# Will this change to a Trainium2 kernel pass its check?

The kernel runs 3 model parts in a row (dino, conformer, roberta) on the 8 cores of one Trainium2 chip. It is written with Tile and Bass and kept as a source tree under src/, which a build step joins into one file. The check builds it, runs it in the instruction-level simulator with the race detector on, and compares the outputs with a reference. The source before the change passes.

## The change

~~~diff
--- a/src/dino/plan.py
+++ b/src/dino/plan.py
@@ -54,7 +54,6 @@
         self.vec = ColumnVectors(self.nc, "dino", {name: rows_of(ins[name]) for name in WIDE})
         self.vec_load = self.vec.load(keep)
         bias_row.on_act = True
-        self.first_loads = bias_row
         ahead = (*first, ln1, bias_row, self.raw_q, self.prog.rank_load())
         self.stream.plan(*ahead, x[1], self.raw_k, *x[2:], self.raw_v, self.vec_load)
     def plan_late_loads(self):
--- a/src/dino/start.py
+++ b/src/dino/start.py
@@ -32,7 +32,7 @@
     def begin(self):
         k, nc = self.k, self.k.nc
         nc.scalar.preload_act_table_set("natural_log_exp_and_others")
-        k.stream.upto(k.first_loads)
+        k.stream.upto(k.x_loads[1])
         k.consts.first()
         k.consts.epsilon(EPS)
         make_guard_constants(k)
@@ -40,9 +40,8 @@
         store_gain(k)
         self.chunks = [Chunk(k, c, self.lease, self.turn_ps) for c in range(NC)]
         first = self.chunks[0]
-        k.stream.upto(k.x_loads[1], behind=first.count(range(0, 1)))
-        first.count(range(1, 2))
-        k.stream.upto(k.x_loads[2], behind=first.count(range(2, 3)))
+        k.stream.upto(k.x_loads[2], behind=first.count(range(0, 1)))
+        first.count(range(1, 3))
         first.scale()
         first.normalize()
         scale_weights(k, COL_Q01, raw(k.raw_q), HD, range(Q_EARLY), nc.vector)
~~~

## Review

The diff drops first_loads from src/dino/plan.py and changes the arguments of stream.upto in src/dino/start.py. This grep asks where first_loads, x_loads, upto and the behind argument are defined and used across src/.

~~~text
$ grep -rnE 'first_loads|x_loads|upto\(|behind' src
src/dino/start.py:35:        k.stream.upto(k.first_loads)
src/dino/start.py:43:        k.stream.upto(k.x_loads[1], behind=first.count(range(0, 1)))
src/dino/start.py:45:        k.stream.upto(k.x_loads[2], behind=first.count(range(2, 3)))
src/dino/start.py:56:        k.stream.upto(k.raw_v, behind=scaled)
src/dino/start.py:98:        k.stream.upto(k.vec_load)
src/dino/start.py:124:        k.stream.upto(k.w_o[2], behind=k.chunk_stored, depth=EASY)
src/dino/start.py:125:        k.stream.upto(k.gate[0], depth=STEADY)
src/dino/start.py:126:        k.stream.upto(k.gate[1], depth=BRISK)
src/dino/ln2.py:79:    k.stream.upto(k.up[1], behind=k.got_all, depth=EASY)
src/dino/ln2.py:92:    k.stream.upto(k.gate[2], behind=k.ln2_done, depth=EASY)
src/dino/ln2.py:93:    k.stream.upto(k.up[2], depth=STEADY)
src/dino/ln2.py:94:    k.stream.upto(k.up[3], depth=BRISK)
src/dino/ln2.py:98:    k.stream.upto(k.w_down.loads[5], depth=BRISK)
src/dino/plan.py:48:        x = self.x_loads = [None, *(load for (load,) in x)]
src/dino/plan.py:57:        self.first_loads = bias_row
src/dino/gate_up.py:60:            k.stream.upto(k.w_down)
src/schedule.py:49:        self.stream.upto(self.conformer.f1up, depth=BRISK)
src/schedule.py:50:        self.stream.upto(self.conformer.last_vector, depth=EASY)
src/schedule.py:79:            self.stream.upto(self.roberta.w[0, "w_q"], depth=EASY)
src/schedule.py:82:            self.stream.upto(self.roberta.w[0, "w_v"], depth=EASY)
src/common/stream.py:61:    def upto(self, weight, behind=None, depth=RING):
src/common/stream.py:62:        self._run(self.todo.index(weight.loads[-1]) + 1, behind, depth)
src/common/stream.py:63:    def run_kib(self, kib, behind=None, depth=RING):
src/common/stream.py:68:        self._run(n, behind, depth)
src/common/stream.py:69:    def _run(self, n, behind, depth):
src/common/stream.py:71:            self._issue(self.todo.pop(0), self.held if behind is None else behind, depth)
src/common/stream.py:72:            behind = self.held = None
src/common/stream.py:73:    def _issue(self, load, behind, depth):
src/common/stream.py:79:        if behind is not None:
src/common/stream.py:80:            follow(self.tc, section, behind, "the stream moves on behind this")
src/roberta/steps.py:32:            return k.stream.run_kib(kib, behind=k.last_pe, depth=depth)
src/conformer/mlp_1.py:16:        c.stream.upto(c.wo.loads[3], behind=own_turn.moments.last, depth=STEADY)
src/conformer/mlp_1.py:60:        c.stream.upto(c.wo, depth=STEADY)
src/conformer/mlp_2.py:18:        c.stream.upto(c.f2down, behind=mlp.silu(0, own), depth=STEADY)
src/conformer/conv.py:72:        c.stream.upto(c.f2up, behind=place_halo(c, 3, u, nc.vector.tensor_copy), depth=STEADY)
src/conformer/attention.py:171:            c.stream.upto(c.wp1.loads[6], behind=first, depth=EASY)
src/conformer/attention.py:174:        c.stream.upto(c.wp2, behind=last, depth=STEADY)
~~~

The grep placed x_loads at src/dino/plan.py:48, first_loads at line 57, and upto at src/common/stream.py:61-62, which indexes todo by weight.loads[-1]. This read asks what x_loads holds and in which order the first loads are planned.

~~~text
$ cat -n src/dino/plan.py | sed -n '1,75p'
1	import concourse.bass as bass
2	from src.common.arena import Area
3	from src.common.names import BF16, CORES, F32, P
4	from src.common.program import Layer
5	from src.common.stream import Load, Weight, fill, weight
6	from src.common.vectors import ColumnVectors, lone_row, rows_of
7	from src.dino.config import CHUNKS, COL_V, D, E, FH, FT, G, H, HD, KH, KN, KT, NC, NT, T, TG, TL
8	AREAS = (
9	    Area("keep", 13, whole=True),
10	    Area("x_in", 23),
11	    Area("ln1", 14),
12	    Area("attention", 74),
13	    Area("exps", 12),
14	    Area("exact", 22),
15	    Area("mlp", 48),
16	    Area("ln2", 6),
17	    Area("gates", 4, bufs=3),
18	    Area("down", 1, bufs=3),
19	    Area("turned_ps", banks=2),
20	    Area("qk_ps", banks=6, bufs=2),
21	    Area("attention_ps", banks=8),
22	    Area("mlp_ps", banks=8),
23	    Area("down_ps", banks=5, bufs=5),
24	    Area("rows_ps", banks=2, bufs=2),
25	)
26	FC = 512
27	NFC = FH // FC
28	FPC = FC // P
29	DR = 4
30	VW = E + 2
31	OUT_CHUNKS = ((0, 2, 0), (0, 2, 1), (2, 2, 0), (2, 2, 1), (4, 2, 0), (4, 2, 1))
32	WIDE = ("b_o", "ls_a", "g_m", "b_m", "b_down", "ls_m", "b_gate", "b_up")
33	class Dino(Layer):
34	    def __init__(self, prog, ins, out):
35	        super().__init__(prog, "dino", AREAS, ins, out)
36	        self.plan_loads()
37	    def plan_loads(self):
38	        x_in, ins, keep = self.areas["x_in"], self.ins, self.areas["keep"]
39	        packed = lambda name: weight(f"dino_{name}", ins[name], KT, packed=True)
40	        self.raw_q, self.raw_k, self.raw_v = packed("w_q"), packed("w_k"), packed("w_v")
41	        widths = [D // 3 if c == 0 else D for c in range(NC)]
42	        tiles = lambda c, w: [x_in.tile([P, w], BF16, f"xt{c}_{lo}") for lo in range(0, D, w)]
43	        self.xt = [tiles(c, w) for c, w in enumerate(widths)]
44	        def chunk(c, i, n):
45	            loads = [(j, slice(j * widths[c], (j + 1) * widths[c]), t) for j, t in enumerate(self.xt[c])]
46	            return [fill(f"dino_x{c}_{j}", t, (t[0:n], ins["x"][i : i + n, cols])) for j, cols, t in loads]
47	        first, *x = [chunk(c, i, n) for c, (i, n) in enumerate(CHUNKS)]
48	        x = self.x_loads = [None, *(load for (load,) in x)]
49	        self.ln1 = x_in.tile([P, 2, KT], BF16, "ln1")
50	        vectors = [ins[name][:].rearrange("(p j) -> p j", j=KT) for name in ("g_a", "b_a")]
51	        ln1 = fill("ln1", self.ln1, *((self.ln1[:, i, :], src) for i, src in enumerate(vectors)))
52	        row = lambda name: ins[name][:]
53	        self.bias_row, bias_row = lone_row("bias_row", x_in, [row("b_q"), row("b_k"), row("b_v")], HD)
54	        self.vec = ColumnVectors(self.nc, "dino", {name: rows_of(ins[name]) for name in WIDE})
55	        self.vec_load = self.vec.load(keep)
56	        bias_row.on_act = True
57	        self.first_loads = bias_row
58	        ahead = (*first, ln1, bias_row, self.raw_q, self.prog.rank_load())
59	        self.stream.plan(*ahead, x[1], self.raw_k, *x[2:], self.raw_v, self.vec_load)
60	    def plan_late_loads(self):
61	        rank = self.prog.rank
62	        self.w_o = self._w_o()
63	        self.w_down = self._w_down(self.nc.sync.snap(rank % 2))
64	        self.gate, self.up = ([self._gate_up(name, c) for c in range(NFC)] for name in ("w_gate", "w_up"))
65	        rows = self.ins["x"][bass.ds(rank // 2 * TL, TL), :].rearrange("(g p) d -> p g d", g=G)
66	        own_x = fill("own_x", self.own_x, (self.own_x[:], rows))
67	        scale = fill("ls_row", self.ls_row, (self.ls_row[:], self.ins["ls_a"][:].partition_broadcast(P)))
68	        pairs = [w for pair in zip(self.gate, self.up) for w in pair]
69	        self.stream.plan(own_x, scale, *self.w_o, *pairs, self.w_down)
70	    def _gate_up(self, name, c):
71	        return weight(f"dino_{name}{c}", self.ins[name][:, c * FC : (c + 1) * FC], 3)
72	    def _w_o(self):
73	        w = self.ins["w_o"]
74	        third = w[:, :].rearrange("(m two s) n -> two s m n", s=HD, two=2)[:, P:HD]
75	        def thirds(m):
~~~

Lines 57-59 of plan.py put raw_q and rank_load between bias_row and x[1], so the changed first upto also issues raw_q, rank_load and x[1] with no behind. This read asks how stream.py places, issues and orders a load.

~~~text
$ cat -n src/common/stream.py | sed -n '1,80p'
1	from src.common.names import BF16, P, bytes_of
2	from src.common.order import follow
3	RING = 6
4	EASY, STEADY, BRISK = 2, 3, 5
5	class Load:
6	    def __init__(self, name, shape, copies, tile=None):
7	        self.name, self.shape, self.copies, self.tile = name, list(shape), copies, tile
8	        self.kib = shape[0] * bytes_of(shape, BF16) // 1024
9	        self.at, self.loads, self.on_act = None, [self], False
10	    def place(self, sbuf):
11	        if self.tile is None:
12	            self.sbuf, self.at = sbuf, sbuf.take(bytes_of(self.shape, BF16), self.name, high=True)
13	            self.tile = sbuf.place(self.at, self.shape, BF16, self.name)
14	        return self.copies(self.tile)
15	    def end(self):
16	        self.sbuf.give(self.at)
17	        self.at = None
18	def fill(name, tile, *copies, on_act=False):
19	    load = Load(name, tile.shape, lambda t: copies, tile)
20	    load.on_act = on_act
21	    return load
22	class Weight:
23	    def __init__(self, name, loads, per, reads=0):
24	        self.name, self.loads, self.per = name, loads, per
25	        self.reads = [reads] * len(loads)
26	    def __call__(self, k, lo=0, n=None):
27	        i, j = divmod(k, self.per)
28	        load = self.loads[i]
29	        if load.at is None:
30	            raise ValueError(f"{load.name} is used before its load or after its end")
31	        part = load.tile[:, j, lo : lo + n if n else load.shape[2]]
32	        if self.reads[i]:
33	            self.reads[i] -= 1
34	            if self.reads[i] == 0:
35	                load.end()
36	        return part
37	    def tiles(self):
38	        return [load.tile for load in self.loads]
39	    def end(self):
40	        for load in self.loads:
41	            load.end()
42	def weight(name, src, per, packed=False, reads=0):
43	    rows, cols = src.shape
44	    order = "(p k) n -> p k n" if packed else "(k p) n -> p k n"
45	    loads = []
46	    for i in range(rows // (per * P)):
47	        part = src[i * per * P : (i + 1) * per * P, :].rearrange(order, p=P)
48	        loads.append(Load(f"{name}_{i}", [P, per, cols], lambda t, part=part: [(t[:], part)]))
49	    return Weight(name, loads, per, reads)
50	class Stream:
51	    def __init__(self, tc, sbuf):
52	        self.tc, self.nc, self.sbuf = tc, tc.nc, sbuf
53	        self.sems = [tc.alloc_semaphore(f"stream{i}") for i in range(RING)]
54	        self.todo, self.sections = [], []
55	        self.held = None
56	    def plan(self, *weights):
57	        for w in weights:
58	            self.todo += w.loads
59	    def hold(self, inst):
60	        self.held = inst
61	    def upto(self, weight, behind=None, depth=RING):
62	        self._run(self.todo.index(weight.loads[-1]) + 1, behind, depth)
63	    def run_kib(self, kib, behind=None, depth=RING):
64	        n = 0
65	        while kib > 0:
66	            kib -= self.todo[n].kib
67	            n += 1
68	        self._run(n, behind, depth)
69	    def _run(self, n, behind, depth):
70	        for _ in range(n):
71	            self._issue(self.todo.pop(0), self.held if behind is None else behind, depth)
72	            behind = self.held = None
73	    def _issue(self, load, behind, depth):
74	        sem = self.sems[len(self.sections) % RING]
75	        copies = load.place(self.sbuf)
76	        with self.tc.tile_critical(name=load.name, done={(sem, 16 * len(copies)): [load.tile]}) as section:
77	            for dst, src in copies:
78	                (self.nc.scalar if load.on_act else self.nc.sync).dma_start(out=dst, in_=src).then_inc(sem, 16)
79	        if behind is not None:
80	            follow(self.tc, section, behind, "the stream moves on behind this")
~~~

The same grep showed start.py lines 35, 43, 45 and 56 among the callers of upto, and the diff alters lines 35 and 43-45. This read asks what begin does between those calls and who reads the loaded tiles first.

~~~text
$ cat -n src/dino/start.py | sed -n '1,75p'
1	from src.common.names import ALU, BF16, F32, P, spread_inner
2	from src.common.stream import BRISK, EASY, STEADY
3	from src.dino.config import (
4	    BIAS_K01, BIAS_Q01, BIAS_QK2, BIAS_V01, BIAS_V2, COL_K01, COL_Q01, COL_QK2, COL_V, E, EPS, HD, KT, NC, T,
5	)
6	from src.dino.guard import Judge, make_guard_constants, squares
7	from src.dino.ln1 import Chunk, store_gain
8	from src.dino.projections import EarlyV, Projection, finish_bias, project, project_bias, raw, scale_weights, swap_head2
9	WARM = 24
10	WARM_BEHIND_TURN, WARM_BEHIND_FIRST = 4, 6
11	Q_EARLY, Q_ON_ACT = 5, 3
12	V_FIRST = 3
13	def ln1_and_qk(k):
14	    with (
15	        k.areas["ln1"] as lease,
16	        k.areas["turned_ps"] as turn_ps,
17	        k.areas["qk_ps"] as qk_ps,
18	    ):
19	        sq = {n: lease.tile([P, T], BF16, f"sq_{n}") for n in ("q01", "k01", "qk2")}
20	        stage = Start(k, lease, turn_ps, qk_ps, sq)
21	        stage.begin()
22	        stage.chunks_and_projections()
23	        stage.judge()
24	    k.areas["x_in"].end()
25	class Start:
26	    def __init__(self, k, lease, turn_ps, qk_ps, sq):
27	        self.k, self.lease, self.turn_ps, self.qk_ps, self.sq = k, lease, turn_ps, qk_ps, sq
28	    def acc(self, name):
29	        return self.qk_ps.tile([P, 512], F32, name)
30	    def project(self, c, peer, *what):
31	        project(self.k, self.qk_ps, c, peer, *what)
32	    def begin(self):
33	        k, nc = self.k, self.k.nc
34	        nc.scalar.preload_act_table_set("natural_log_exp_and_others")
35	        k.stream.upto(k.first_loads)
36	        k.consts.first()
37	        k.consts.epsilon(EPS)
38	        make_guard_constants(k)
39	        k.prog.warm(WARM, self.acc("q01")[:])
40	        store_gain(k)
41	        self.chunks = [Chunk(k, c, self.lease, self.turn_ps) for c in range(NC)]
42	        first = self.chunks[0]
43	        k.stream.upto(k.x_loads[1], behind=first.count(range(0, 1)))
44	        first.count(range(1, 2))
45	        k.stream.upto(k.x_loads[2], behind=first.count(range(2, 3)))
46	        first.scale()
47	        first.normalize()
48	        scale_weights(k, COL_Q01, raw(k.raw_q), HD, range(Q_EARLY), nc.vector)
49	        first.turn()
50	        k.prog.warm(WARM_BEHIND_TURN, self.acc("k01")[:])
51	        first.store(0, on_act=True)
52	        first.store(1, on_act=False)
53	        first.send()
54	        scaled = scale_weights(k, COL_Q01, raw(k.raw_q), HD, range(Q_EARLY, KT - Q_ON_ACT), nc.vector)
55	        scale_weights(k, COL_Q01, raw(k.raw_q), HD, range(KT - Q_ON_ACT, KT), nc.scalar)
56	        k.stream.upto(k.raw_v, behind=scaled)
57	        k.prog.read_rank()
58	    def chunks_and_projections(self):
59	        k, nc, chunks = self.k, self.k.nc, self.chunks
60	        raw_q, raw_k = raw(k.raw_q), raw(k.raw_k)
61	        own_bias = lambda i, a, b: k.bias_row[:, i, a:b]
62	        k.bias_ps = self.acc("qk2")
63	        project_bias(k, BIAS_Q01, 0, raw_q[:, :, 0:P], own_bias(0, 0, P))
64	        q_first = Projection(k, "q01", 0, False, self.qk_ps)
65	        project_bias(k, BIAS_QK2, 0, raw_q[:, :, P:HD], own_bias(0, P, HD))
66	        k.prog.warm(WARM_BEHIND_FIRST, self.acc("k01")[:])
67	        chunks[1].count()
68	        chunks[1].scale()
69	        scale_weights(k, COL_K01, raw_k, P, range(8, KT), nc.vector)
70	        chunks[1].normalize()
71	        scale_weights(k, COL_K01, raw_k, P, range(0, 8), nc.scalar)
72	        project_bias(k, BIAS_K01, 0, raw_k[:, :, 0:P], own_bias(1, 0, P))
73	        project_bias(k, BIAS_QK2, E, raw_k[:, :, P:HD], own_bias(1, P, HD))
74	        finish_bias(k, BIAS_Q01, BIAS_QK2 + 1)
75	        chunks[1].turn()
~~~

stream.py lines 73-80 take a semaphore from a ring of six, put on_act loads on scalar and others on sync, and call follow only when behind is given. This read asks how the rest of _issue orders the reuse of a ring semaphore.

~~~text
$ cat -n src/common/stream.py | sed -n '70,110p'
70	        for _ in range(n):
71	            self._issue(self.todo.pop(0), self.held if behind is None else behind, depth)
72	            behind = self.held = None
73	    def _issue(self, load, behind, depth):
74	        sem = self.sems[len(self.sections) % RING]
75	        copies = load.place(self.sbuf)
76	        with self.tc.tile_critical(name=load.name, done={(sem, 16 * len(copies)): [load.tile]}) as section:
77	            for dst, src in copies:
78	                (self.nc.scalar if load.on_act else self.nc.sync).dma_start(out=dst, in_=src).then_inc(sem, 16)
79	        if behind is not None:
80	            follow(self.tc, section, behind, "the stream moves on behind this")
81	        if depth < RING and len(self.sections) >= depth:
82	            follow(self.tc, section, self.sections[-depth], "leave room for instructions and exchanges")
83	        self.sections.append(section)
~~~

start.py line 7 imports Chunk and store_gain from src/dino/ln1.py, lines 40-45 use them, and the diff merges two count calls into count(range(1, 3)). This read asks what count reads, writes and returns.

~~~text
$ cat -n src/dino/ln1.py | sed -n '1,70p'
1	from src.common.names import BF16, P
2	from src.common.norm import EXP, Moments
3	from src.common.turns import Turn
4	from src.dino.config import CHUNKS, D, EPS, KT
5	from src.dino.traffic import to_pair
6	HALF = KT // 2
7	class Chunk:
8	    def __init__(self, k, c, lease, banks):
9	        self.k, self.c, self.n = k, c, CHUNKS[c][1]
10	        self.norm = Moments(k.prog, lease, 3, EPS, self.n)
11	        rows = lease.tile([P, D], BF16, "rows", bufs=2)
12	        bank_of = lambda n: banks.tile([P, 8 * P], BF16, f"turned{len(self.banks)}")
13	        self.turns = Turn(k.prog, rows, self.norm, bank_of, features=lambda j: slice(j, D, KT))
14	    def count(self, pieces=range(3)):
15	        xs = [t[0 : self.n, lo : lo + 512] for t in self.k.xt[self.c] for lo in range(0, t.shape[1], 512)]
16	        for i in pieces:
17	            last = self.norm.count(xs[i])
18	        if 2 in pieces:
19	            self.norm.aggregate()
20	        return last
21	    def scale(self):
22	        self.norm.invert(EXP)
23	    def normalize(self):
24	        for i, t in enumerate(self.k.xt[self.c]):
25	            w = t.shape[1]
26	            last = self.turns.normalize(slice(i * w, (i + 1) * w), t[0 : self.n])
27	        return last
28	    def turn(self):
29	        self.banks = []
30	        for half in range(2):
31	            self.banks.append(self.turns.turn(range(half * HALF, (half + 1) * HALF)))
32	    def store(self, half, on_act):
33	        to = self.k.h_own[self.c][:, half * HALF : (half + 1) * HALF]
34	        self.k.chunk_stored = self.turns.read_bank(self.banks[half], to, on_act)
35	    def send(self):
36	        k, c = self.k, self.c
37	        to_pair(k, f"h{c}", (k.h_peer[c][:], k.h_own[c][:]))
38	def store_gain(k):
39	    k.nc.gpsimd.tensor_copy(k.ga[:], k.ln1[:, 0, :])
~~~

Chunk.count returns what its last norm.count returned, aggregating after it only with piece 2. Open hazards are an early reuse of stream semaphores, a lost behind for raw_q, an earlier behind for raw_k, and memory taken earlier. The question here is how the library treats done in tile_critical.

~~~text
$ grep -rnE 'tile_critical|done=|done:|\bdone\b.*sem|sem.*\bdone\b' lib/concourse
(library or docs, not printed)
~~~

The grep pointed to lib/concourse/tile_rust.pyi lines 849-854, where tile_critical takes done as a map from a semaphore and a count to tiles; its treatment was not shown. This read asks what that page states about reuse of a semaphore named in done.

~~~text
$ cat -n lib/concourse/tile_rust.pyi | sed -n '846,912p'
(library or docs, not printed)
~~~

The stub at lines 849-855 gives only the signature of tile_critical and no rule on semaphore reuse, so that hazard stays open. The question here is what the docs pages state about done, cumulative counts and a second section on the same semaphore.

~~~text
$ grep -rnE '`done|done=|done`|same semaphore|semaphore.*(reuse|again|earlier section|cumulative)' docs
(library or docs, not printed)
~~~

Line 147 of docs/trainium-docs/programming-models/02-tile.md says values are counted from the entry of a section and sections may share a semaphore. This read of lines 138-168 asks which orders Tile itself keeps between two sections that share one.

~~~text
$ cat -n docs/trainium-docs/programming-models/02-tile.md | sed -n '138,168p'
(library or docs, not printed)
~~~

Lines 147 and 157 of 02-tile.md have values counted from entry, and this core's increment of a semaphore listed in done= held until the section before it has its full count, which orders ring reuse. The question is where take, place, give, follow, rank_load, hold, consts and attention-area memory are defined and called.

~~~text
$ grep -rnE 'rank_load|\.take\(|def (take|give|place|follow|first|epsilon|make_guard_constants|read_rank|hold)\b|\.hold\(|\b[Cc]onsts = |areas\["(keep|attention|exact)"\]|class Consts|self\.ga\b' src
src/dino/down.py:59:    k.areas["keep"].end()
src/dino/sidejobs.py:37:        self.run(lambda: k.vec.turn(bank, k.consts.ident), lambda: k.vec.store(k.areas["keep"]))
src/dino/guard.py:8:def make_guard_constants(k):
src/dino/guard.py:9:    nc, keep = k.nc, k.areas["keep"]
src/dino/plan.py:38:        x_in, ins, keep = self.areas["x_in"], self.ins, self.areas["keep"]
src/dino/plan.py:58:        ahead = (*first, ln1, bias_row, self.raw_q, self.prog.rank_load())
src/dino/plan.py:97:        keep, att = self.areas["keep"], self.areas["attention"]
src/dino/plan.py:101:        self.ga, self.ba = keep.tile([P, KT], F32, "ga"), self.ln1[:, 1, :]
src/dino/attention.py:152:        with k.areas["exact"] as exact:
src/dino/attention.py:156:    k.areas["attention"].end()
src/common/arena.py:7:    def take(self, n, high=False):
src/common/arena.py:17:    def give(self, at, n):
src/common/arena.py:33:    def take(self, n, who, high=False):
src/common/arena.py:35:        at = self.space.take(n, high)
src/common/arena.py:40:    def give(self, at):
src/common/arena.py:45:    def place(self, at, shape, dtype, name, bufs=1, tag=None):
src/common/arena.py:80:            return self.memory.take(n, f"{self.name}.{tag}")
src/common/arena.py:82:            self.at = self.memory.take(self.area.size, self.name)
src/common/arena.py:101:        self.psum, self.at = psum, psum.take(BANK * BANKS, "banks")
src/common/stream.py:10:    def place(self, sbuf):
src/common/stream.py:12:            self.sbuf, self.at = sbuf, sbuf.take(bytes_of(self.shape, BF16), self.name, high=True)
src/common/stream.py:59:    def hold(self, inst):
src/common/order.py:2:def follow(tc, later, earlier, reason):
src/common/constants.py:14:    def first(self):
src/common/constants.py:26:    def epsilon(self, value):
src/common/program.py:16:        self.consts = Constants(self.nc, self.arena.areas("program", Area("constants", 3, whole=True))["constants"])
src/common/program.py:17:    def rank_load(self):
src/common/program.py:23:    def read_rank(self):
src/common/program.py:37:        self.arena, self.counters, self.consts = prog.arena, prog.counters, prog.consts
src/build.py:181:    def place(name):
src/roberta/plan.py:28:        self.recv = [self.areas["keep"].tile([P, D], BF16, f"recv{i}") for i in range(4)]
src/roberta/plan.py:29:        self.landing = self.areas["keep"].tile([P, TEXTS, D], BF16, "landing")
src/roberta/plan.py:42:    def place(self):
src/roberta/plan.py:43:        keep = self.areas["keep"]
src/roberta/plan.py:70:                tiles = [self.areas["keep"].tile([P, D], BF16, f"row_{what}{site}{layer}") for what in "gs"]
src/conformer/mlp.py:115:        c.stream.hold(multiply(0))
src/conformer/plan.py:57:    def place(self):
src/conformer/plan.py:58:        keep = self.areas["keep"]
src/conformer/attention.py:155:    with c.areas["attention"] as c.ph:
~~~

The grep placed take and give in src/common/arena.py, area takes at lines 80-82, and hold's caller at src/conformer/mlp.py:115; rank_load is at program.py:17. This read asks whether taking raw_q at the high end earlier can displace the constants and ln1 takes.

~~~text
$ cat -n src/common/arena.py | sed -n '1,80p'
1	from concourse.tile import free_sbuf_bytes_per_partition
2	from src.common.names import BANK, BANKS, F32, bytes_of
3	GRAIN = 32
4	class Space:
5	    def __init__(self, size):
6	        self.free = [(0, size)]
7	    def take(self, n, high=False):
8	        gaps = reversed(self.free) if high else self.free
9	        gap = next((g for g in gaps if g[1] - g[0] >= n), None)
10	        if gap is None:
11	            return None
12	        first, end = gap
13	        at = end - n if high else first
14	        i = self.free.index(gap)
15	        self.free[i : i + 1] = [g for g in ((first, at), (at + n, end)) if g[0] < g[1]]
16	        return at
17	    def give(self, at, n):
18	        self.free = sorted([*self.free, (at, at + n)])
19	        joined = []
20	        for first, end in self.free:
21	            if joined and joined[-1][1] == first:
22	                joined[-1] = (joined[-1][0], end)
23	            else:
24	                joined.append((first, end))
25	        self.free = joined
26	class Memory:
27	    def __init__(self, pool, size, grain):
28	        self.pool, self.grain, self.space = pool, grain, Space(size)
29	        self.taken = {}
30	        self.tags = 0
31	    def grains(self, n):
32	        return -(-n // self.grain) * self.grain
33	    def take(self, n, who, high=False):
34	        n = self.grains(n)
35	        at = self.space.take(n, high)
36	        if at is None:
37	            raise MemoryError(f"{who} wants {n} bytes; free: {self.space.free}; taken:\n{self.map()}")
38	        self.taken[at] = n, who
39	        return at
40	    def give(self, at):
41	        n, _ = self.taken.pop(at)
42	        self.space.give(at, n)
43	    def map(self):
44	        return "\n".join(f"  {at:6d} {n:6d} {who}" for at, (n, who) in sorted(self.taken.items()))
45	    def place(self, at, shape, dtype, name, bufs=1, tag=None):
46	        self.tags += 1
47	        return self.pool.tile(shape, dtype, name=name, tag=tag or f"{name}.{self.tags}", bufs=bufs, offset=at)
48	class Arena:
49	    def __init__(self, tc, stack):
50	        size = free_sbuf_bytes_per_partition(tc) // GRAIN * GRAIN
51	        self.sbuf = Memory(stack.enter_context(tc.sbuf_pool(name="sbuf", bufs=1)), size, GRAIN)
52	        self.psum = Memory(stack.enter_context(tc.psum_pool(name="psum", bufs=1)), BANK * BANKS, BANK)
53	    def areas(self, layer, *areas):
54	        return {a.name: Lease(self.psum if a.banks else self.sbuf, layer, a) for a in areas}
55	class Area:
56	    def __init__(self, name, kib=0, banks=0, whole=False, bufs=1):
57	        self.name, self.banks, self.whole, self.bufs = name, banks, whole, bufs
58	        self.size = BANK * banks or 1024 * kib
59	class Ring:
60	    def __init__(self, at, size, bufs, tag):
61	        self.at, self.size, self.bufs, self.tag = at, size, bufs, tag
62	class Lease:
63	    def __init__(self, memory, layer, area):
64	        self.memory, self.area, self.name = memory, area, f"{layer} {area.name}"
65	        self.rings, self.used, self.at = {}, 0, None
66	    def tile(self, shape, dtype, name, tag=None, bufs=None):
67	        tag, bufs = tag or name, bufs or self.area.bufs
68	        if tag not in self.rings:
69	            size = self.memory.grains(bytes_of(shape, dtype))
70	            self.memory.tags += 1
71	            self.rings[tag] = Ring(self._take(size * bufs, tag), size, bufs, f"{self.name}.{tag}.{self.memory.tags}")
72	        ring = self.rings[tag]
73	        assert bytes_of(shape, dtype) <= ring.size, f"{name}: larger than the first tile of {ring.tag}"
74	        return self.memory.place(ring.at, shape, dtype, name, ring.bufs, ring.tag)
75	    def _take(self, n, tag):
76	        self.used += n
77	        if self.used > self.area.size:
78	            raise MemoryError(f"{self.name}: {self.used} bytes with {tag}, its plan says {self.area.size}")
79	        if not self.area.whole:
80	            return self.memory.take(n, f"{self.name}.{tag}")
~~~

Space.take serves a low take from the first gap that fits and a high take, such as that of raw_q, from the last that fits (arena.py:7-16), so advancing raw_q shows no displacement in one free span; total occupancy was not summed. Left unread: follow in order.py, rank_load and read_rank in program.py, constants.first, Moments.count. The question is whether the changed kernel passes.

## Verdict

1. The change: raw_q, rank_load and x[1] follow bias_row in plan.py:58-59. They are now issued at start.py:35 with no behind. raw_k, formerly behind count(range(2, 3)), is now behind count(range(0, 1)).
2. Lost order: behind adds one edge from a count to the first load of a run (stream.py:71-80). With done=, Tile holds each body instruction behind earlier work on the tensors that it touches, and a later access that depends on what the body does with a listed tile waits for that tile's value (02-tile.md:153). Where the listed values are true (line 168), readers of a listed tile do not rest on behind.
3. Semaphores: the ring has six (stream.py:74), so later loads share semaphores with early ones. With done=, values count from section entry, and this core's increment of a listed semaphore is held until the section before it has its full count (lines 147, 157). Closed as a semaphore race.
4. Deadlock: such a wait looks back to an earlier load. raw_k waits for count 0, which reads the first x tile, loaded earlier. A cycle is unlikely; rank_load and follow were not read, so this is weighed as open.
5. Counts: pieces 1 and 2 run in the same order, and 2 in range(1, 3) still aggregates (ln1.py:14-20). Values hold.
6. Memory: raw_q is now taken high before the rows tiles of the chunks are taken low (start.py:35 and 41, ln1.py:11, stream.py:12). Displacement is unlikely; totals were not summed, so this stays open but light.
7. The heaviest risk is ring reuse, which Tile orders; likely the kernel passes.

Forecast: passes.

## The check

~~~text
tile_stack_dino_conformer_roberta.py: 47 modules, 3697 lines
Relative error of output 0 in the simulator: 2.994e-03
Relative error of output 1 in the simulator: 4.730e-03
Relative error of output 2 in the simulator: 6.871e-03
1 passed
~~~

## What the pass rests on

The run passed with relative errors up to 6.871e-03. The listed value at stream.py line 76 counts all copies of a load, and ln1 and bias_row have several. The question here is where the library names RaceCondition and SemaphoreRace.

~~~text
$ grep -rnE 'SemaphoreRace|RaceCondition' lib/concourse
(library or docs, not printed)
~~~

fill takes a tile that it is given (stream.py:18-21); plan.py line 53 gives bias_row three sources. This read of src/common/vectors.py asks how many copies lone_row lists.

~~~text
$ cat -n src/common/vectors.py | sed -n '1,60p'
1	from src.common.constants import ones_at
2	from src.common.names import ALU, BF16, F32, P
3	from src.common.stream import Load, fill
4	def rows_of(ap, width=P):
5	    if len(ap.shape) == 1:
6	        return ap.rearrange("(m p) -> m p", p=width)
7	    return ap.rearrange("j (m p) -> (j m) p", p=width)
8	class ColumnVectors:
9	    def __init__(self, nc, name, vectors, width=P):
10	        self.nc, self.name, self.width, self.vectors = nc, name, width, vectors
11	        self.first, self.total = {}, 0
12	        for vector, src in vectors.items():
13	            self.first[vector] = self.total
14	            self.total += src.shape[0]
15	    def load(self, lease):
16	        self.rows = lease.tile([self.total, self.width], BF16, f"{self.name}_rows")
17	        at = lambda v: self.rows[self.first[v] : self.first[v] + self.vectors[v].shape[0], :]
18	        return fill(f"{self.name}_rows", self.rows, *((at(v), src) for v, src in self.vectors.items()))
19	    def turn(self, bank, ident):
20	        n, w = self.total, self.width // P
21	        self.turned = bank[:, 0 : (n + n % 2) * w].rearrange("p (w n) -> p w n", w=w)[:, :, 0:n]
22	        for i in range(w):
23	            last = self.nc.tensor.transpose(self.turned[:, i, :], self.rows[:, i :: w], ident[0:n, 0:n])
24	        return last
25	    def store(self, lease):
26	        w = self.width // P
27	        self.cols = lease.tile([P, w * self.total], F32, f"{self.name}_cols")
28	        out = self.cols[:].rearrange("p (n w) -> p w n", w=w)
29	        return self.nc.vector.tensor_copy(out, self.turned)
30	    def count(self, vector):
31	        return self.vectors[vector].shape[0] * self.width // P
32	    def __call__(self, vector, i=0, n=1):
33	        at = self.first[vector] * (self.width // P) + i
34	        return self.cols[:, at : at + n]
35	class ColumnBlocks:
36	    def __init__(self, nc, ins, *blocks):
37	        of = lambda names, width: {name: rows_of(ins[name], width) for name in names}
38	        self.blocks = [ColumnVectors(nc, f"block{i}", of(*block), block[1]) for i, block in enumerate(blocks)]
39	    def loads(self, lease):
40	        return [block.load(lease) for block in self.blocks]
41	    def make(self, i, bank, ident, lease):
42	        turned = self.blocks[i].turn(bank, ident)
43	        self.blocks[i].store(lease)
44	        return turned
45	    def block_of(self, vector):
46	        return next(block for block in self.blocks if vector in block.vectors)
47	    def __call__(self, vector, i=0, n=1):
48	        return self.block_of(vector)(vector, i, n)
49	class RowVectors:
50	    def __init__(self, nc, vectors):
51	        self.nc, self.vectors, self.names = nc, vectors, list(vectors)
52	    def load(self, lease):
53	        width = self.vectors[self.names[0]].shape[0]
54	        self.rows = lease.tile([len(self.names), width], BF16, "row_vectors")
55	        copies = ((self.rows[i : i + 1, :], src[:].unsqueeze(0)) for i, src in enumerate(self.vectors.values()))
56	        return fill("row_vectors", self.rows, *copies)
57	    def make_selectors(self, lease):
58	        n = len(self.names)
59	        self.pick = lease.tile([n, n, P], BF16, "pick")
60	        self.nc.gpsimd.memset(self.pick[:], 0.0)
~~~

The earlier grep placed rank_load at src/common/program.py line 17 and read_rank at line 23, which were left unread. This read asks on which tile and how many copies the rank section works, since, as the seventh load, it takes the ring semaphore of the first x load again.

~~~text
$ cat -n src/common/program.py | sed -n '8,36p'
8	from src.common.stream import Stream, fill
9	class Program:
10	    def __init__(self, tc, stack):
11	        self.tc, self.nc = tc, tc.nc
12	        self.arena, self.counters = Arena(tc, stack), Counters(tc)
13	        self.exchange, self.stream = Exchange(tc, stack), Stream(tc, self.arena.sbuf)
14	        self.backlog = Backlog(self.exchange)
15	        self.ranks, self.sides = {}, {}
16	        self.consts = Constants(self.nc, self.arena.areas("program", Area("constants", 3, whole=True))["constants"])
17	    def rank_load(self):
18	        src = self.nc.partition_id_tensor
19	        self.rank_in = self.consts.lease.tile([1, 1], src.dtype, "rank")
20	        return fill("rank", self.rank_in, (self.rank_in[:], src[:, :]))
21	    def ask(self, engine):
22	        return engine.value_load(self.rank_in[:], min_val=0, max_val=CORES - 1)
23	    def read_rank(self):
24	        self.rank = self.ask(self.nc.sync)
25	    def read_sides(self, engine):
26	        rank = self.ranks[engine.engine] = engine.snap(self.ask(engine))
27	        own = engine.snap(rank % 2)
28	        self.sides[engine.engine] = own, engine.snap(1 - own)
29	        return self.sides[engine.engine]
30	    def warm(self, n, acc):
31	        return warm(self.nc, self.consts.zeros, acc, n)
32	    def preload(self, func):
33	        self.nc.scalar.preload_act_table(func)
34	class Layer:
35	    def __init__(self, prog, name, areas, ins, out):
36	        self.prog, self.tc, self.nc = prog, prog.tc, prog.nc
~~~

RaceCondition is the parent of SemaphoreRace (race_detector.pyi:41-42); neither lone_row's copies nor the rank count's effect was shown beyond one copy for rank at program.py:20. After raw_q lost its behind, readers rest on the count at stream.py line 76. Does a lower count for the tile fail?

stream.py line 76 lists each loaded tile at 16 times its copies, so that Tile makes readers wait until the whole load has landed. The change removed the behind edge of raw_q, the first load of its run, and that edge held back a load, not a reader of one, so the readers rest on this count. The patch keeps the full count listed without a tile, so that reuse of the ring stays ordered, and lists the tile at 1. Readers may then go on before the whole load has landed, and the race detector should likely find a read that its DMA does not precede.

~~~diff
--- a/src/common/stream.py
+++ b/src/common/stream.py
@@ -73,7 +73,7 @@
     def _issue(self, load, behind, depth):
         sem = self.sems[len(self.sections) % RING]
         copies = load.place(self.sbuf)
-        with self.tc.tile_critical(name=load.name, done={(sem, 16 * len(copies)): [load.tile]}) as section:
+        with self.tc.tile_critical(name=load.name, done={(sem, 16 * len(copies)): [], (sem, 1): [load.tile]}) as section:
             for dst, src in copies:
                 (self.nc.scalar if load.on_act else self.nc.sync).dma_start(out=dst, in_=src).then_inc(sem, 16)
         if behind is not None:
~~~

The build likely accepts the patch, and the run should stop with a RaceCondition or its SemaphoreRace kind, likely at an early reader of an x tile, ln1, bias_row or raw_q whose wait is met before the load is complete.

~~~text
tile_stack_dino_conformer_roberta.py: 47 modules, 3697 lines
E   concourse.bass_interp.WorkerRaceCondition: Worker process crashed during simulation: 1 (exit code 1), 2 (exit code 1), 3 (exit code 1), 4 (exit code 1), 5 (exit code 1), 6 (exit code 1), 7 (exit code 1), 8 (exit code 1)
E   Worker 1 raised bass_rust.SemaphoreRace: DVE (I-246) waits for semaphore $101 stream0 >= 1, which can be met part-way through SP (I-145) (incremented it to 16): on hardware the wait may pass before all of it has landed.
E   (The other workers' errors are in this exception's `raised`, and on stderr.)
1 failed
~~~

## Why

The changed start.py line 35 issues raw_q, rank_load and x[1] without the behind edge that held raw_q before. Each load still lists its tile at src/common/stream.py line 76 at 16 times its copies, and the changed kernel passed. With each tile listed at 1 and the full count kept without a tile, worker 1 raised SemaphoreRace: DVE waited for stream0 >= 1, which SP's increment to 16 can meet part-way. The first load on stream0 is the first x load, which both versions issue first, and the patch touched every stream load; so the runs isolate neither the moved loads, nor the earlier edge of raw_k, nor the reuse of the six semaphores. To carry away: in these runs the kernel held with each tile listed at its load's full count, and raced with each tile listed at 1.

Read before the verdict: src/dino/plan.py:1-75, src/common/stream.py:1-80, src/dino/start.py:1-75, src/common/stream.py:70-110, src/dino/ln1.py:1-70, lib/concourse/tile_rust.pyi:846-912, docs/trainium-docs/programming-models/02-tile.md:138-168, src/common/arena.py:1-80.
